# Will this change to a Trainium2 kernel pass its check?

The kernel runs 3 model parts in a row (qformer, siglip, santa) on the 8 cores of one Trainium2 chip. It is written with Tile and Bass and kept as a source tree under src/, which a build step joins into one file. The check builds it, runs it in the instruction-level simulator with the race detector on, and compares the outputs with a reference. The source before the change passes.

## The change

~~~diff
--- a/src/common/attend.py
+++ b/src/common/attend.py
@@ -1,6 +1,7 @@
 from concourse import mybir
 from src.common.arena import BF, F32
 from src.common.matmul import chain
+from src.common.warm import BANK
 ALU = mybir.AluOpType
 ACT = mybir.ActivationFunctionType
 class Rings:
@@ -82,15 +83,20 @@
             weights(step - lead)
         if 0 <= step - lead - 1:
             weigh(step - lead - 1)
+    last = [(rings.rows, read[-1]), (rings.shifted, exped[-1]), (rings.sums, summed[-1]), (rings.outputs, freed[-1])]
+    for banks, mark in last:
+        for bank in banks:
+            if bank != BANK:
+                s.hand(bank, mark)
+    s.hand(k.attn.pT, (pe, pe.n))
+    for t in (k.attn.diag, k.attn.maxes, k.attn.recip):
+        s.hand(t, freed[-1])
     return freed[-1]
 class Scratch:
     def __init__(self, put):
         self.diag, self.pT = put("a_diag", [128, 4, 128], BF), put("a_pT", [128, 24, 128], BF)
         self.maxes, self.recip = put("a_maxes", [128, 8], F32), put("a_recip", [128, 512], F32)
         self.tensors = [self.diag, self.pT, self.maxes, self.recip]
-    def meet(self, s, rings, *more):
-        s.dve.meet(self.diag, self.maxes, self.recip, *rings.rows, *rings.outputs, *more)
-        s.act.meet(self.pT, self.recip, *rings.shifted, *rings.sums)
     def views(self, units, tiles):
         weights = self.pT[:, 0 : units * tiles, :].rearrange("p (u t) q -> p u t q", t=tiles)
         return self.diag, weights, self.maxes, self.recip
--- a/src/common/ffn.py
+++ b/src/common/ffn.py
@@ -13,6 +13,7 @@
                 a = pe.did(ins)
                 act.wait(a)
                 marks.append(act.did(nc.scalar.activation(hid[0:n, m, :], ps[m], ACT.Gelu_apprx_tanh, bias=bias(m))))
+                s.hand(banks[m], marks[-1])
     s.hand(hid, marks[-1])
     return marks
 def down(k, s, w, hid, ready, y, i, blocks, banks):
@@ -33,5 +34,6 @@
         line, copy = (s.dve, nc.vector.tensor_copy) if (turn + i) % 2 else (s.act, nc.scalar.copy)
         line.wait(a)
         marks.append(line.did(copy(out[:, j - lo : j - lo + n, :, :], ps.rearrange("p (j s t) -> p j s t", j=n, t=32))))
+        s.hand(banks[turn], marks[-1])
     s.hand(y.give[i], *marks)
 
--- a/src/common/lines.py
+++ b/src/common/lines.py
@@ -1,7 +1,7 @@
 import re
 class Line:
-    def __init__(self, engine, sem, psum):
-        self.engine, self.sem, self.psum, self.n = engine, sem, psum, 0
+    def __init__(self, engine, sem):
+        self.engine, self.sem, self.n = engine, sem, 0
     def did(self, ins):
         ins.then_inc(self.sem, 1)
         self.n += 1
@@ -9,19 +9,15 @@
     def wait(self, *marks):
         for line, n in marks:
             self.engine.wait_ge(line.sem, n)
-    def meet(self, *tensors):
-        tensors = [self.psum[t] if isinstance(t, int) else t for t in tensors]
-        self.engine.clobber_nop([self.engine.lower_ap(t[:]) for t in tensors])
-        self.engine.drain()
     def settle(self):
         if self.n:
             self.engine.wait_ge(self.sem, self.n)
 class Section:
     def __init__(self, k, name):
         self.k, self.name, self.done, self.handed = k, name, {}, set()
-        nc, psum = k.nc, k.arena.psum
+        nc = k.nc
         engines = {"pe": nc.tensor, "act": nc.scalar, "dve": nc.vector, "pool": nc.gpsimd}
-        self.pe, self.act, self.dve, self.pool = (Line(e, k.sems[n], psum) for n, e in engines.items())
+        self.pe, self.act, self.dve, self.pool = (Line(e, k.sems[n]) for n, e in engines.items())
         self.lines = self.pe, self.act, self.dve, self.pool
     def hand(self, tensor, *marks):
         tensor = self.k.arena.psum[tensor] if isinstance(tensor, int) else tensor
--- a/src/common/norm.py
+++ b/src/common/norm.py
@@ -7,10 +7,6 @@
     def __init__(self, put):
         self.cen, self.out, self.sq = put("n_cen", [128, 288], F32), put("n_out", [128, 288], F32), put("n_sq", [128, 288], BF)
         self.near, self.rstd = put("n_near", [128, 288], BF), put("n_rstd", [128, 32], F32)
-    def meet(self, s, bank, *more):
-        s.dve.meet(self.near, self.cen, self.sq, self.out, self.rstd, bank, *more)
-        s.act.meet(self.rstd, bank + 1)
-        s.pool.meet(self.out, self.cen)
 def total(k, ps, xb, r):
     def make(view):
         out = r[:] if view is None else view
@@ -52,6 +48,8 @@
     a = pe.did(chain(nc, var, [(ones[:], sq[:, j, :]) for j in [*range(own), *range(twice)]]))
     act.wait(a)
     a = act.did(nc.scalar.activation(rstd, var, ACT.Ln, scale=1.0 / (128 * n), bias=k.consts.eps(eps)))
+    s.hand(bank, centered)
+    s.hand(bank + 1, a)
     act.wait(a)
     a = act.did(nc.scalar.activation(rstd, rstd, ACT.Exp, scale=-0.5))
     if fill:
--- a/src/qformer/layer.py
+++ b/src/qformer/layer.py
@@ -17,12 +17,9 @@
     k.x.scatter("mix0", p.mix_got[0][:], p.mix_give[:])
 def first_out(k, p):
     with Section(k, "q_keys") as s:
-        s.pe.meet(4, *MEMORY)
         memory.keys_out(k, s, p, 0, memory.keys(k, s, p, 0, range(4)))
         inputs.turn_own(k, s, p, 3, k.stack2.turn(k, s, 4))
     with Section(k, "q_out0") as s:
-        k.norm.meet(s, 1, 0, p.r, *p.x[0].give, p.xb)
-        s.pe.meet(p.w_o, 0, 1, 2)
         ps, a = project(k, s, lambda c: p.w_o[:, c, :], lambda c: p.mix_got[0][:, c, :], 8, 6, 0)
         marks = []
         def rest(s):
@@ -35,7 +32,6 @@
     k.x.scatter("k", p.kT[:], p.k_give[:])
 def cross_queries(k, p):
     with Section(k, "q_cross_q") as s:
-        s.pe.meet(p.w_cq, 2, 3)
         memory.values(k, s, p, 0)
         memory.values(k, s, p, 1)
         s.hand(p.v_give, (s.act, s.act.n))
@@ -46,15 +42,11 @@
     k.x.scatter("v", p.v[:], p.v_give[:])
 def cross_half(k, p):
     with Section(k, "q_cross") as s:
-        k.attn.meet(s, CROSS, p.mix_give)
-        s.pe.meet(p.kT, 0, 1, 2, 3)
         cross_attention.run(k, s, p)
         warm(k, 12)
     k.x.scatter("mix1", p.mix_got[1][:], p.mix_give[:])
 def second_out(k, p):
     with Section(k, "q_out1") as s:
-        k.norm.meet(s, 1, 0, p.r, *p.x[0].give, p.xb)
-        s.pe.meet(p.w_co, 0, 1, 2)
         ps, a = project(k, s, lambda c: p.w_co[:, c, :], lambda c: p.mix_got[1][:, c, :], 8, 6, 0)
         residual.close(k, s, p, ps, (a,), ("q_g_c", "q_b_c", "q_b_down"), [lambda s: warm(k, 2), lambda s: warm(k, 3)])
         p.b_up.make(k, s, lambda j, m: p.w_up[:, j, 128 * m : 128 * m + 128], 6, "q_b_c", [(0, 3, 128, "q_b_up", 0)], 3)
@@ -63,9 +55,6 @@
     p.x[1].send(k)
 def ffn(k, p):
     with Section(k, "q_ffn") as s:
-        s.pe.meet(p.w_up, *range(5))
-        s.act.meet(p.hid, p.b_up.cols, *p.y.give, 0, 1, 2, 3)
-        s.dve.meet(*p.y.give, 4, 6)
         marks = up(k, s, p.w_up, p.x[1], BLOCKS, p.b_up.col, p.hid, (0, 1, 2))
         k.stack4.turn(k, s, 5)
         down(k, s, p.w_down, p.hid, marks, p.y, 0, BLOCKS, (3, 4))
@@ -76,9 +65,6 @@
         warm(k, 16)
     p.y.send(k, 1)
 def close(k, s, p):
-    k.norm.meet(s, 1, 0, 3, 4, p.r, p.xb, p.y0T)
-    s.act.meet(4)
-    s.pe.meet(*range(5))
     ps, a = p.y.fold(k, s, 0)
     fill = [lambda s: warm(k, 2), lambda s: warm(k, 3), lambda s: warm(k, 4)]
     return residual.close(k, s, p, ps, (a,), ("q_g_m", "q_b_m", None), fill, end=True)
--- a/src/santa/layer.py
+++ b/src/santa/layer.py
@@ -15,24 +15,16 @@
     k.stream.load(p.v_nat, (p.v_nat[80:81, :, 3, :], row), reads=[k.v_rows])
 def queries_half(k, p):
     with Section(k, "t_queries") as s:
-        s.pe.meet(*p.w_q, 4, 5)
-        s.dve.meet(p.q_give, 4, p.b_q.cols)
-        s.act.meet(p.q_give, 5, p.b_q.cols)
         projections.queries(k, s, p)
     k.x.scatter("t_q", p.q_got[:, 0:8, :], p.q_give[:])
 def attention_half(k, p):
     with Section(k, "t_attention") as s:
-        s.dve.meet(k.attn.maxes, k.attn.recip, p.diag, p.mix_give, 0, 1, 2, 6)
-        s.act.meet(p.pT, k.attn.recip, 3, 4, 5)
-        s.pe.meet(p.kT, *range(7))
         attention.run(k, s, p)
         warm(k, 14)
     k.x.gather("t_mix", p.mix_all[:], p.mix_give[:])
 def out_half(k, p):
     nc, ones, ident = k.nc, k.consts.ones, k.consts.ident
     with Section(k, "t_out") as s:
-        s.dve.meet(p.y, 0)
-        s.pe.meet(*p.w_o, 0)
         ps = k.arena.bank(0)[0:96, 0:256]
         nc.tensor.matmul(ps, lhsT=ones[0:1, 0:96], rhs=p.rows[:, 128:384], start=True, stop=False)
         res = p.res_got[:].rearrange("p c (b i) -> p (c b) i", i=2)
--- a/src/schedule.py
+++ b/src/schedule.py
@@ -78,17 +78,18 @@
         qformer.cross_queries(k, p)
         st.after(p.v)
         qformer_load.late(k, p, st)
-        qformer_load.ffn_weights(k, p, st)
         qformer.cross_half(k, p)
         st.after(p.mix_got[1])
-        siglip_load.loads(k, s, st)
+        qformer_load.ffn_weights(k, p, st)
         qformer.second_out(k, p)
         st.after(p.x[1].all[1])
-        siglip_load.rest_weights(k, s, st)
+        siglip_load.loads(k, s, st)
+        siglip_load.up_rest(k, s, st)
         qformer.ffn(k, p)
         pack(k, s)
         st.after(p.y.got[1])
         siglip_load.out_weights(k, s, st, slice(0, 4))
+        siglip_load.down_rest(k, s, st)
         between(k, p, s)
         st.after(s.x[0].all[1])
         siglip_load.out_weights(k, s, st, slice(4, 8))
--- a/src/siglip/layer.py
+++ b/src/siglip/layer.py
@@ -10,16 +10,11 @@
 ALU = mybir.AluOpType
 def attention(k, p):
     with Section(k, "s_attention") as s:
-        k.attn.meet(s, ATTEND, p.mix_give, p.ext_give, p.qk, p.b_pack.cols)
-        s.act.meet(p.qk, p.v, p.b_pack.cols, 5)
-        s.pe.meet(p.w_qkv, 3, 4, 5, 6)
         heads.run(k, s, p)
         warm(k, 14)
     k.x.scatter_heads("s_mix", p.mix_got, p.mix_give, p.ext_give)
 def out(k, p):
     with Section(k, "s_out") as s:
-        k.norm.meet(s, 1, 0, p.r, *p.x[0].give, p.xb)
-        s.pe.meet(*p.w_o, 0, 1, 2)
         ps, a = project(k, s, lambda c: p.w_o[c // 4][:, c % 4, :] if c < 8 else p.w_o[1][:, 4, :], lambda c: p.mix_got[:, c, :], 9, 9, 0)
         residual.middle(k, s, p, ps, a)
         k.nc.scalar.preload_act_table_set("gelu_apprx_tanh_and_others")
@@ -27,12 +22,7 @@
     rest.run(k, p)
 def ffn(k, p):
     with Section(k, "s_ffn") as s:
-        s.pe.meet(p.w_up, *range(4))
-        s.act.meet(p.hid, p.b_up.cols, *p.y.give, *range(6))
-        s.dve.meet(*p.y.give, 6)
         marks = up(k, s, p.w_up, p.x[1], FF_BLOCKS, p.b_up.col, p.hid, range(4))
-        for bank in (1, 2):
-            s.hand(bank, marks[bank])
         down(k, s, p.w_down, p.hid, marks, p.y, 0, FF_BLOCKS, (4, 5, 6))
     p.y.send(k, 0)
     with Section(k, "s_down") as s:
@@ -41,8 +31,6 @@
         warm(k, 12)
     p.y.send(k, 1)
 def close(k, s, p):
-    k.norm.meet(s, 1, 0, p.y1T, p.xb)
-    s.pe.meet(0, 1, 2)
     ps, a = p.y.fold(k, s, 0)
     def tokens(lo, hi):
         s.dve.wait(a)
--- a/src/siglip/load.py
+++ b/src/siglip/load.py
@@ -7,8 +7,9 @@
         st.load(t, (t[:], blocks(k, name)))
 def up_weights(k, p, st):
     st.load(p.w_up, (p.w_up[:], blocks(k, "w_up")[:, :, bass.ds(k.pid * FF, FF)]))
-def rest_weights(k, p, st):
+def up_rest(k, p, st):
     st.load(p.up_rest, (p.up_rest[:], blocks(k, "w_up")[:, :, 8 * FF :]))
+def down_rest(k, p, st):
     st.load(p.down_rest, (p.down_rest[:], k.ins["siglip_w_down"][8 * FF :, :].rearrange("(j p) c -> p j c", p=REST)))
 def down_weights(k, p, st):
     src = k.ins["siglip_w_down"]
--- a/src/siglip/rest.py
+++ b/src/siglip/rest.py
@@ -9,8 +9,6 @@
     nc = k.nc
     cols = lambda i: slice(REST * i, REST * i + REST)
     with Section(k, "s_rest") as s:
-        s.pe.meet(p.up_rest, p.down_rest, 4, 5, 6)
-        s.act.meet(p.hid_rest, p.b_rest.cols, 4, 5)
         for i in range(2):
             ps = k.arena.bank(4 + i)[0:REST, 0:32]
             a = s.pe.did(chain(nc, ps, [(p.up_rest[:, j, cols(i)], p.x[1].own(j)) for j in range(9)]))
~~~

## Review

The diff removes meet from Line in src/common/lines.py, along with its clobber_nop and drain, and keeps wait, settle and Section.hand. The question for this file is what Section does at entry and exit, and which waits remain for a tile whose memory was used by an earlier one.

~~~text
$ cat -n src/common/lines.py | sed -n '1,80p'
1	import re
2	class Line:
3	    def __init__(self, engine, sem, psum):
4	        self.engine, self.sem, self.psum, self.n = engine, sem, psum, 0
5	    def did(self, ins):
6	        ins.then_inc(self.sem, 1)
7	        self.n += 1
8	        return self, self.n
9	    def wait(self, *marks):
10	        for line, n in marks:
11	            self.engine.wait_ge(line.sem, n)
12	    def meet(self, *tensors):
13	        tensors = [self.psum[t] if isinstance(t, int) else t for t in tensors]
14	        self.engine.clobber_nop([self.engine.lower_ap(t[:]) for t in tensors])
15	        self.engine.drain()
16	    def settle(self):
17	        if self.n:
18	            self.engine.wait_ge(self.sem, self.n)
19	class Section:
20	    def __init__(self, k, name):
21	        self.k, self.name, self.done, self.handed = k, name, {}, set()
22	        nc, psum = k.nc, k.arena.psum
23	        engines = {"pe": nc.tensor, "act": nc.scalar, "dve": nc.vector, "pool": nc.gpsimd}
24	        self.pe, self.act, self.dve, self.pool = (Line(e, k.sems[n], psum) for n, e in engines.items())
25	        self.lines = self.pe, self.act, self.dve, self.pool
26	    def hand(self, tensor, *marks):
27	        tensor = self.k.arena.psum[tensor] if isinstance(tensor, int) else tensor
28	        for line, n in marks:
29	            self.done.setdefault((line.sem, n), []).append(tensor[:])
30	        self.handed.add(tensor.name)
31	    def counted(self, sem, total, *tensors):
32	        self.done[(sem, total)] = [t[:] for t in tensors]
33	        self.handed.update(t.name for t in tensors)
34	    def __enter__(self):
35	        self.guard = self.k.tc.tile_critical(name=self.name, done=self.done)
36	        self.guard.__enter__()
37	        return self
38	    def __exit__(self, kind, value, trace):
39	        if kind is None:
40	            tensors = self.k.arena.tensors
41	            for line in self.lines:
42	                if not line.n:
43	                    continue
44	                body = " ".join(str(i) for i in self.k.nc.cur_bb.bb.instructions if str(i.engine) == str(line.engine.engine))
45	                named = dict.fromkeys(re.findall(r"sym_ap\(([^)]*)\)", body))
46	                rest = [tensors[n][:] for n in named if n in tensors and n not in self.handed]
47	                self.done.setdefault((line.sem, line.n), []).extend(rest)
48	        return self.guard.__exit__(kind, value, trace)
~~~

Section passes a dict done to tile_critical, keyed by semaphore and count; a tile handed in the section drops out of the final-count list at lines 46-47. Does src/ keep any meet, three-argument Line or rest_weights that the diff misses, and where are tiles handed and sections opened?

~~~text
$ grep -rnE '\.meet\(|def meet|Line\(|rest_weights|\.hand\(|counted\(|tile_critical|BANK\b|arena\.psum|self\.psum' src
src/schedule.py:87:        siglip_load.rest_weights(k, s, st)
src/common/norm.py:10:    def meet(self, s, bank, *more):
src/common/norm.py:11:        s.dve.meet(self.near, self.cen, self.sq, self.out, self.rstd, bank, *more)
src/common/norm.py:12:        s.act.meet(self.rstd, bank + 1)
src/common/norm.py:13:        s.pool.meet(self.out, self.cen)
src/common/warm.py:1:BANK = 7
src/common/warm.py:7:        k.nc.tensor.matmul(k.arena.bank(BANK), lhsT=k.consts.ones[:], rhs=k.warm.source[:], start=True, stop=True)
src/common/arena.py:12:        self.psum = [nc.alloc_psum_tensor(f"bank{i}", [128, 512], F32) for i in range(8)]
src/common/arena.py:13:        self.tensors = {t.name: t for t in self.psum}
src/common/arena.py:29:        ap = self.psum[i][:]
src/common/lines.py:4:        self.engine, self.sem, self.psum, self.n = engine, sem, psum, 0
src/common/lines.py:12:    def meet(self, *tensors):
src/common/lines.py:13:        tensors = [self.psum[t] if isinstance(t, int) else t for t in tensors]
src/common/lines.py:22:        nc, psum = k.nc, k.arena.psum
src/common/lines.py:24:        self.pe, self.act, self.dve, self.pool = (Line(e, k.sems[n], psum) for n, e in engines.items())
src/common/lines.py:27:        tensor = self.k.arena.psum[tensor] if isinstance(tensor, int) else tensor
src/common/lines.py:31:    def counted(self, sem, total, *tensors):
src/common/lines.py:35:        self.guard = self.k.tc.tile_critical(name=self.name, done=self.done)
src/common/stream.py:19:        with self.k.tc.tile_critical(name=f"load{self.turn}", done={(sem, 16 * len(pieces)): tensors}):
src/common/setup.py:10:        s.counted(sem, 16, c.id32)
src/common/setup.py:13:        s.hand(c.ones, a)
src/common/setup.py:14:        s.hand(k.warm.source, b)
src/common/setup.py:20:            s.counted(sem, 16, t)
src/common/setup.py:26:            s.counted(sem, 16, t)
src/common/setup.py:31:                s.counted(sem, 16 * len(k.stack.parts), k.stack.raw)
src/common/setup.py:45:        s.counted(sem, 16 * len(parts), stack.raw, *[t for t, *_ in extra])
src/common/ffn.py:16:    s.hand(hid, marks[-1])
src/common/ffn.py:36:    s.hand(y.give[i], *marks)
src/common/attend.py:91:    def meet(self, s, rings, *more):
src/common/attend.py:92:        s.dve.meet(self.diag, self.maxes, self.recip, *rings.rows, *rings.outputs, *more)
src/common/attend.py:93:        s.act.meet(self.pT, self.recip, *rings.shifted, *rings.sums)
src/qformer/self_attention.py:39:    s.hand(p.mix_give, a)
src/qformer/layer.py:20:        s.pe.meet(4, *MEMORY)
src/qformer/layer.py:24:        k.norm.meet(s, 1, 0, p.r, *p.x[0].give, p.xb)
src/qformer/layer.py:25:        s.pe.meet(p.w_o, 0, 1, 2)
src/qformer/layer.py:38:        s.pe.meet(p.w_cq, 2, 3)
src/qformer/layer.py:41:        s.hand(p.v_give, (s.act, s.act.n))
src/qformer/layer.py:49:        k.attn.meet(s, CROSS, p.mix_give)
src/qformer/layer.py:50:        s.pe.meet(p.kT, 0, 1, 2, 3)
src/qformer/layer.py:56:        k.norm.meet(s, 1, 0, p.r, *p.x[0].give, p.xb)
(82 lines in all)
~~~

The grep shows schedule.py line 87 as the one call of rest_weights listed, and the diff rewrites it; its list stops at 40 of 82 lines, so meet calls in later files stay unseen. In the schedule, which loads and layers stand in what order, and where are the regions placed?

~~~text
$ cat -n src/schedule.py | sed -n '1,80p'
1	from src.common.arena import BF, F32, Arena
2	from src.common.attend import Scratch
3	from src.common.consts import Consts
4	from src.common.exchange import Exchanges
5	from src.common.lines import Section
6	from src.common.norm import Norm
7	from src.common.rows_out import natural, store
8	from src.common.setup import more_vectors, setup
9	from src.common.stream import Stream
10	from src.common.warm import Warm
11	from src.common.vectors import Columns, Stack
12	from src.qformer import layer as qformer
13	from src.qformer import load as qformer_load
14	from src.qformer.plan import Plan as QformerPlan
15	from src.santa import layer as santa
16	from src.santa import load as santa_load
17	from src.santa import residual as santa_residual
18	from src.santa.plan import Plan as SantaPlan
19	from src.siglip import layer as siglip
20	from src.siglip import load as siglip_load
21	from src.siglip import residual as siglip_residual
22	from src.siglip.pack import pack
23	from src.siglip.plan import Plan as SiglipPlan
24	class Memory:
25	    def __init__(self, a):
26	        self.kept = a.region("kept", 25 * 1024)
27	        self.early = a.region("early", 42752)
28	        self.outs = a.region("outs", 24576)
29	        self.siglip = a.region("siglip", 29120)
30	        self.siglip_out = a.region("siglip_out", 20736)
31	        self.work = a.region("work", 62 * 1024)
32	        self.last = self.work.again(36 * 1024)
33	class State:
34	    def __init__(self, tc, ins, outs):
35	        self.tc, self.nc, self.ins, self.outs = tc, tc.nc, ins, outs
36	        self.arena = Arena(self.nc)
37	        self.memory = m = Memory(self.arena)
38	        put = m.kept.put
39	        self.sems = {n: tc.alloc_semaphore("line_" + n) for n in ("pe", "act", "dve", "pool")}
40	        self.consts, self.norm, self.attn = Consts(self, put), Norm(put), Scratch(put)
41	        self.stack, self.stack2, self.stack3, self.stack4 = (Stack(put, f"stack{i}", n) for i, n in enumerate((3, 19, 39, 100)))
42	        columns = Columns(self.stack, self.stack2, self.stack3, self.stack4)
43	        self.col, self.wide, self.cols, self.col16 = columns.col, columns.wide, columns.cols, columns.col16
44	        self.stream, self.warm = Stream(self), Warm(put, BF)
45	        self.y0_all = self.nc.dram_tensor("y0_all", [256, 768], BF)
46	        self.y1_all = self.nc.dram_tensor("y1_all", [256, 1152], BF)
47	        self.v_rows = self.nc.dram_tensor("v_rows", [12, 128], BF)
48	        self.w_rest = self.nc.dram_tensor("w_rest", [128, 1152], BF)
49	def between(k, p, s):
50	    with Section(k, "q_end") as sec:
51	        a = qformer.close(k, sec, p)
52	        siglip_residual.enter(k, sec, s, p.y0T, a)
53	    s.x[0].send(k)
54	def last(k, s, t):
55	    with Section(k, "s_end") as sec:
56	        santa_residual.enter(k, sec, t, s.y1T, siglip.close(k, sec, s))
57	    t.h.send(k)
58	    k.x.scatter("t_res", t.res_got[:], t.res_give[:].rearrange("p (s f) -> p s f", s=8))
59	def run(tc, ins, outs):
60	    k = State(tc, ins, outs)
61	    m, st = k.memory, k.stream
62	    p, s, t = QformerPlan(m), SiglipPlan(m), SantaPlan(m)
63	    with tc.manual_schedule():
64	        halves = [*p.x, p.y, *s.x, s.y, t.h]
65	        names = ["k", "v", "mix0", "mix1", "y0", "s_mix", "y1", "t_res", "t_q", "t_mix", "t_y", *[n for h in halves for n in h.names()]]
66	        k.x = Exchanges(k, names, [*p.shared(), *s.shared(), *t.shared(), k.y0_all, k.y1_all])
67	        setup(k, p)
68	        qformer_load.first(k, p, st)
69	        qformer.self_half(k, p)
70	        st.after(p.mix_got[0])
71	        qformer_load.cross(k, p, st)
72	        qformer_load.later_vectors(k, k.stack3)
73	        more_vectors(k, "vectors3", k.nc.sync, k.stack3)
74	        qformer.first_out(k, p)
75	        extra = [*siglip_load.vectors(k, k.stack4), *santa_load.vectors(k, t, k.stack4)]
76	        more_vectors(k, "vectors4", k.nc.sync, k.stack4, extra)
77	        siglip_load.out_rest(k, st)
78	        qformer.cross_queries(k, p)
79	        st.after(p.v)
80	        qformer_load.late(k, p, st)
~~~

The grep points to src/common/stream.py line 19, where each load opens its own tile_critical with a count of 16 per piece. Which semaphore does a load take, what does after(tile) make it wait for, and what stands ahead on its queue?

~~~text
$ cat -n src/common/stream.py | sed -n '1,60p'
1	SLOTS = 8
2	RUN = 768
3	def chunks(n, run=RUN):
4	    parts = -(-n // run)
5	    cuts = [n * i // parts for i in range(parts + 1)]
6	    return [slice(a, b) for a, b in zip(cuts, cuts[1:])]
7	class Stream:
8	    def __init__(self, k):
9	        self.k, self.turn, self.gate = k, 0, None
10	        self.ring = [k.tc.alloc_semaphore(f"ring{i}") for i in range(SLOTS)]
11	    def take(self):
12	        self.turn += 1
13	        return self.ring[(self.turn - 1) % SLOTS]
14	    def load(self, tensor, *parts, reads=(), run=RUN, queue=None):
15	        sem, queue = self.take(), queue or self.k.nc.sync
16	        gate, self.gate = self.gate, None
17	        tensors = [t[:] for t in (tensor, gate, *reads) if t is not None]
18	        pieces = [(v[..., c], x[..., c]) for v, x in parts for c in chunks(v.shape[-1], run)]
19	        with self.k.tc.tile_critical(name=f"load{self.turn}", done={(sem, 16 * len(pieces)): tensors}):
20	            if gate is not None:
21	                queue.keepalive_nop([queue.lower_ap(gate[:])])
22	            for view, source in pieces:
23	                queue.dma_start(out=view, in_=source).then_inc(sem, 16)
24	    def after(self, buffer):
25	        self.gate = buffer
~~~

Streaming loads take eight ring semaphores in turn, and after(tile) puts a keepalive_nop only ahead of the next load. schedule.py lines 24-32 place regions, with last carved from work. Neither shows how done or the removed clobber_nop turns into waits. Where does the library define tile_critical, clobber_nop, keepalive_nop and manual_schedule?

~~~text
$ grep -rnE 'def tile_critical|clobber_nop|keepalive_nop|manual_schedule|class .*Critical|critical.*done|done.*critical' lib/concourse
(library or docs, not printed)
~~~

The grep found tile_critical in lib/concourse/tile_rust.pyi at line 849, with related text at lines 667-673 and 1127, and clobber_nop in bass_primitives_rust.pyi at line 180. What does tile_critical promise on entry for tiles its body writes without a nop, and how are done counts waited for?

~~~text
$ cat -n lib/concourse/tile_rust.pyi | sed -n '846,925p'
(library or docs, not printed)
~~~

The stub at tile_rust.pyi lines 849-855 gives the signature, with done mapping a semaphore and value to access patterns, and does not show the entry waits. What do the pages under docs/ say of tile_critical with done, first accesses inside its body, clobber_nop and overwriting a predecessor's memory?

~~~text
$ grep -rnE 'done=|clobber_nop|tile_critical.*(wait|first|semaphore)|critical section.*(wait|reset|clear|first)' docs
(library or docs, not printed)
~~~

The page programming-models/02-tile.md holds the rules at lines 118-180: Tile adds no waits between the instructions of a body, done values count from entry, and lines 149-180 say how ordering is shared. Which accesses in a done section does Tile order itself?

~~~text
$ cat -n docs/trainium-docs/programming-models/02-tile.md | sed -n '134,182p'
(library or docs, not printed)
~~~

02-tile.md lines 153-154 and 168 answer the part on Tile's own order: in a section with done=, Tile holds a body instruction back until prior work on its tensors is finished; in code that is not in a body, and where a body begins and ends, it also orders accesses to tensors that alloc_sbuf_tensor_at put on shared bytes under different names; the kernel has to list true values. Removed meets thus matter less than the new hands. The diff hands ring banks, pT, diag, maxes and recip in attend.py: which engines read these, and does each last mark cover them?

~~~text
$ cat -n src/common/attend.py | sed -n '7,86p'
7	    def __init__(self, rows, shifted, sums, outputs):
8	        self.rows, self.shifted, self.sums, self.outputs = rows, shifted, sums, outputs
9	    def banks(self):
10	        return [*self.rows, *self.shifted, *self.sums, *self.outputs]
11	def attend(k, s, units, tiles, values, scale, rings, scratch, finish, fill=()):
12	    nc, ones, ident = k.nc, k.consts.ones, k.consts.ident
13	    pe, act, dve = s.pe, s.act, s.dve
14	    diag, pT, maxes, recip = scratch
15	    pieces = -(-tiles // 4)
16	    each = tiles // pieces
17	    groups, value_marks = values
18	    fill, read, turned, exped, freed, summed = list(fill), [], [], [], [], []
19	    def maxima(u):
20	        q, keys, ready = units[u]
21	        pe.wait(*ready)
22	        for c in range(pieces):
23	            i = u * pieces + c
24	            if i >= len(rings.rows):
25	                pe.wait(read[i - len(rings.rows)])
26	            ps = k.arena.bank(rings.rows[i % len(rings.rows)])[:, 0 : 128 * each]
27	            a = pe.did(nc.tensor.matmul(ps, lhsT=q, rhs=keys[:, 128 * each * c : 128 * each * (c + 1)], start=True, stop=True))
28	            dve.wait(a)
29	            read.append(dve.did(nc.vector.tensor_reduce(maxes[:, 2 * u + c : 2 * u + c + 1], ps, mybir.AxisListType.X, ALU.max)))
30	        top, a = maxes[:, 2 * u : 2 * u + 1], read[-1]
31	        if pieces == 2:
32	            dve.wait(a)
33	            a = dve.did(nc.vector.tensor_tensor(top, top, maxes[:, 2 * u + 1 : 2 * u + 2], ALU.max))
34	        dve.wait(a)
35	        turned.append(dve.did(nc.vector.tensor_scalar(diag[:, u, :], ident[:], top, -1.0, ALU.mult, ALU.mult)))
36	    def weights(u):
37	        q, keys, _ = units[u]
38	        pe.wait(turned[u])
39	        for c in range(pieces):
40	            i = u * pieces + c
41	            if i >= len(rings.shifted):
42	                pe.wait(exped[i - len(rings.shifted)])
43	            ps = k.arena.bank(rings.shifted[i % len(rings.shifted)])[:, 0 : 128 * each]
44	            shift = diag[:, u, :].unsqueeze(1).broadcast_to([128, each, 128])
45	            nc.tensor.matmul(ps, lhsT=ones[:], rhs=shift, start=True, stop=False)
46	            for t in range(each):
47	                at = 128 * (each * c + t)
48	                ins = nc.tensor.matmul(ps[:, 128 * t : 128 * t + 128], lhsT=keys[:, at : at + 128], rhs=q, start=False, stop=t == each - 1)
49	            a = pe.did(ins)
50	            act.wait(a)
51	            exped.append(act.did(nc.scalar.activation(pT[:, u, each * c : each * (c + 1), :], ps, ACT.Exp, scale=scale)))
52	    def weigh(u):
53	        if u >= len(rings.sums):
54	            pe.wait(summed[u - len(rings.sums)])
55	        if u >= len(rings.outputs):
56	            pe.wait(freed[u - len(rings.outputs)])
57	        total = k.arena.bank(rings.sums[u % len(rings.sums)])[:, 0:128]
58	        for c in range(pieces):
59	            pe.wait(exped[u * pieces + c])
60	            pairs = [(ones[:], pT[:, u, t, :]) for t in range(each * c, each * (c + 1))]
61	            ins = chain(nc, total, pairs, start=c == 0, stop=c == pieces - 1)
62	        a = pe.did(ins)
63	        r = recip[:, 128 * (u % 4) : 128 * (u % 4) + 128]
64	        act.wait(a)
65	        a = act.did(nc.scalar.activation(r, total, ACT.Ln))
66	        summed.append(a)
67	        act.wait(a)
68	        inverse = act.did(nc.scalar.activation(r, r, ACT.Exp, scale=-1.0))
69	        pe.wait(*value_marks)
70	        o = k.arena.bank(rings.outputs[u % len(rings.outputs)])
71	        for rows, cols, value in groups(u):
72	            ins = chain(nc, o[rows, cols], [(value(t), pT[:, u, t, :]) for t in range(tiles)])
73	        a = pe.did(ins)
74	        freed.append(finish(u, o, r, (inverse, a)))
75	    n, lead = len(units), 1 if len(rings.rows) == 2 else 2
76	    for step in range(n + lead + 1):
77	        if step < n:
78	            maxima(step)
79	        if fill:
80	            fill.pop(0)(s)
81	        if 0 <= step - lead < n:
82	            weights(step - lead)
83	        if 0 <= step - lead - 1:
84	            weigh(step - lead - 1)
85	    return freed[-1]
86	class Scratch:
~~~

In attend.py each ring's reads of rows (line 29), shifted (line 51) and sums (line 65) are on one engine, so their last marks cover the ring; freed comes from finish at line 74, unshown. Which functions take PSUM banks, run norm, return finish marks or attend, so that a handed bank has another user in its section?

~~~text
$ grep -rnE '\.bank\([^B]|Rings\(|norm\.(run|make|[a-z]+)\(k|normal|def finish|stack[0-9]?\.turn|[^_]turn\(k|attend\(k|\.fold\(k|cols\.make|project\(k' src
src/common/turn.py:5:    ps = k.arena.bank(bank, BF)[:, 0 : n * rows].rearrange("p (j r) -> p j r", r=rows)
src/common/turn.py:12:    ps = k.arena.bank(bank, BF)[0:cols, 0 : 128 * n]
src/common/norm.py:27:    mean, var = (k.arena.bank(b)[:, 0:width] for b in (bank, bank + 1))
src/common/halves.py:31:        ps = k.arena.bank(bank)[:, 0 : 32 * self.cuts[-1]]
src/common/vectors.py:19:        ps = k.arena.bank(bank, BF)[:, 0 : self.rows]
src/common/ffn.py:7:    ps = [k.arena.bank(banks[m])[0:n, 0:256] for m, n in enumerate(blocks)]
src/common/ffn.py:25:        ps = k.arena.bank(banks[turn])[:, 0 : 256 * n]
src/common/out_proj.py:4:def project(k, s, rows, mix, n_in, nb, bank):
src/common/out_proj.py:5:    ps = k.arena.bank(bank)[:, 0 : nb * 32].rearrange("p (j t) -> p j t", t=32)
src/common/attend.py:11:def attend(k, s, units, tiles, values, scale, rings, scratch, finish, fill=()):
src/common/attend.py:26:            ps = k.arena.bank(rings.rows[i % len(rings.rows)])[:, 0 : 128 * each]
src/common/attend.py:43:            ps = k.arena.bank(rings.shifted[i % len(rings.shifted)])[:, 0 : 128 * each]
src/common/attend.py:57:        total = k.arena.bank(rings.sums[u % len(rings.sums)])[:, 0:128]
src/common/attend.py:70:        o = k.arena.bank(rings.outputs[u % len(rings.outputs)])
src/common/carry.py:9:        ps = k.arena.bank(bank)
src/qformer/self_attention.py:9:def project(k, s, p):
src/qformer/self_attention.py:11:    kps, qps = a.bank(3)[:, 0:256], a.bank(4)[:, 0:256]
src/qformer/self_attention.py:12:    vps = a.bank(5)[:, 0:256].rearrange("p (t c) -> p t c", c=128)
src/qformer/self_attention.py:15:    turned = k.stack.turn(k, s, 6)
src/qformer/self_attention.py:38:    a = attend(k, s, units, 2, (groups, made), SCALE, SELF, k.attn.views(3, 2), heads.finish(k, s, p), fill)
src/qformer/layer.py:15:        work = self_attention.project(k, s, p)
src/qformer/layer.py:16:        self_attention.run(k, s, p, work, lambda s: memory.turn(k, s, p))
src/qformer/layer.py:22:        inputs.turn_own(k, s, p, 3, k.stack2.turn(k, s, 4))
src/qformer/layer.py:26:        ps, a = project(k, s, lambda c: p.w_o[:, c, :], lambda c: p.mix_got[0][:, c, :], 8, 6, 0)
src/qformer/layer.py:43:        s.dve.wait(k.stack3.turn(k, s, 4))
src/qformer/layer.py:58:        ps, a = project(k, s, lambda c: p.w_co[:, c, :], lambda c: p.mix_got[1][:, c, :], 8, 6, 0)
src/qformer/layer.py:70:        k.stack4.turn(k, s, 5)
src/qformer/layer.py:82:    ps, a = p.y.fold(k, s, 0)
src/qformer/plan.py:5:SELF = Rings(rows=(0, 1), shifted=(2, 3), sums=(5,), outputs=(4,))
src/qformer/plan.py:6:CROSS = Rings(rows=(0, 1), shifted=(2, 3), sums=(5,), outputs=(4, 6))
src/qformer/memory.py:7:def turn(k, s, p):
src/qformer/memory.py:14:    nc, ps = k.nc, k.arena.bank(MEMORY[b])
src/qformer/memory.py:24:    ps = k.arena.bank(MEMORY[b])
src/qformer/memory.py:29:    ps = k.arena.bank(MEMORY[b])[:, 0:384]
src/qformer/heads.py:24:def finish(k, s, p):
src/qformer/cross_attention.py:11:    ps = k.arena.bank(3)[:, 0:256]
src/qformer/cross_attention.py:17:    a = attend(k, s, units, 8, (heads.whole(lambda t: p.v[:, t, :]), []), SCALE, CROSS, k.attn.views(3, 8), heads.finish(k, s, p))
src/santa/layer.py:9:        keys.turn(k, s, p, (3, 4, 5, 6))
src/santa/layer.py:36:        ps = k.arena.bank(0)[0:96, 0:256]
src/santa/projections.py:8:    ps = k.arena.bank(2)[:, 0:12]
(58 lines in all)
~~~

Line 27 of src/common/norm.py takes bank and bank + 1 for mean and variance, which the diff now hands at centered and at the Ln mark. The grep shows project using bank 0 beside norm in the qformer sections; its last 18 lines were cut. Which engines read the two norm banks, and does any read come after those marks?

~~~text
$ cat -n src/common/norm.py | sed -n '1,75p'
1	from concourse import mybir
2	from src.common.arena import BF, F32
3	from src.common.matmul import chain
4	ALU = mybir.AluOpType
5	ACT = mybir.ActivationFunctionType
6	class Norm:
7	    def __init__(self, put):
8	        self.cen, self.out, self.sq = put("n_cen", [128, 288], F32), put("n_out", [128, 288], F32), put("n_sq", [128, 288], BF)
9	        self.near, self.rstd = put("n_near", [128, 288], BF), put("n_rstd", [128, 32], F32)
10	    def meet(self, s, bank, *more):
11	        s.dve.meet(self.near, self.cen, self.sq, self.out, self.rstd, bank, *more)
12	        s.act.meet(self.rstd, bank + 1)
13	        s.pool.meet(self.out, self.cen)
14	def total(k, ps, xb, r):
15	    def make(view):
16	        out = r[:] if view is None else view
17	        ins = k.nc.vector.tensor_tensor(out, ps, xb[:], ALU.add)
18	        return (out, ins) if view is None else ins
19	    return make
20	def layer_norm(k, s, x, ready, own, twice, width, eps, gain, bank, cuts, emit, fill=()):
21	    nc, norm, ones = k.nc, k.norm, k.consts.ones
22	    pe, act, dve, pool = s.pe, s.act, s.dve, s.pool
23	    n = own + twice
24	    view = lambda t, m: t[:, 0 : m * width].rearrange("p (j t) -> p j t", t=width)
25	    over = lambda ap, m: ap.unsqueeze(1).broadcast_to([128, m, width])
26	    cen, sq, out, rstd = view(norm.cen, own), view(norm.sq, own), view(norm.out, n), norm.rstd[:, 0:width]
27	    mean, var = (k.arena.bank(b)[:, 0:width] for b in (bank, bank + 1))
28	    fill, near = list(fill), x
29	    if callable(x):
30	        near, total = view(norm.near, own), x
31	        dve.wait(*ready)
32	        pe.wait(dve.did(total(near)))
33	        x, a = total(None)
34	        dve.wait(dve.did(a))
35	    else:
36	        pe.wait(*ready)
37	    if fill:
38	        fill.pop(0)(s)
39	    a = pe.did(chain(nc, mean, [(ones[:], near[:, j, :]) for j in [*range(own), *range(twice)]]))
40	    dve.wait(a)
41	    centered = dve.did(nc.vector.scalar_tensor_tensor(cen, over(mean, own), -1.0 / (128 * n), x, ALU.mult, ALU.add))
42	    pool.wait(centered)
43	    g = pool.did(nc.gpsimd.tensor_tensor(out[:, 0:own, :], cen, gain(0, own), ALU.mult))
44	    if twice:
45	        pool.settle()
46	        g = pool.did(nc.gpsimd.tensor_tensor(out[:, own:n, :], cen[:, 0:twice, :], gain(own, n), ALU.mult))
47	    dve.settle()
48	    a = dve.did(nc.vector.tensor_tensor(sq, cen, cen, ALU.mult))
49	    if fill:
50	        fill.pop(0)(s)
51	    pe.wait(a)
52	    a = pe.did(chain(nc, var, [(ones[:], sq[:, j, :]) for j in [*range(own), *range(twice)]]))
53	    act.wait(a)
54	    a = act.did(nc.scalar.activation(rstd, var, ACT.Ln, scale=1.0 / (128 * n), bias=k.consts.eps(eps)))
55	    act.wait(a)
56	    a = act.did(nc.scalar.activation(rstd, rstd, ACT.Exp, scale=-0.5))
57	    if fill:
58	        fill.pop(0)(s)
59	    dve.wait(a, g)
60	    for lo, hi in zip(cuts, cuts[1:]):
61	        emit(lo, hi, out[:, lo:hi, :], over(rstd, hi - lo))
~~~

In norm.py the mean bank is read at DVE line 41 and the variance bank at ACT line 54, each before its hand. The fill at line 50 runs between these two reads, the fill at line 58 and emit at line 61 after both; the sections q_end and s_end also call enter. Do MEMORY, those calls or the other layer_norm sites use banks 1 and 2 after the hands?

~~~text
$ grep -rnE '^MEMORY|ATTEND =|RINGS? =|layer_norm\(k|carry\(k|turn_own\(k|columns\(k|natural\(k|bank\([0-9]\)|turn_rows\(k|store\(k|[^.]turn\(k, s, .*[0-9]\)|\.make\(k|freed|return s\.(dve|act)\.did|return (dve|act|a)' src
src/schedule.py:97:        natural(k, "y0_rows", p.y0T, p.y0, 6, (3,))
src/schedule.py:117:        natural(k, "y1_rows", s.y1T, s.y1, 9, (6, 7))
src/schedule.py:122:        store(k, k.outs[0], k.y0_all)
src/schedule.py:123:        store(k, k.outs[1], k.y1_all)
src/schedule.py:125:        santa.store(k, t, outs[2])
src/common/norm.py:20:def layer_norm(k, s, x, ready, own, twice, width, eps, gain, bank, cuts, emit, fill=()):
src/common/arena.py:30:        return ap if dtype == F32 else ap.bitcast(dtype)
src/common/rows_out.py:3:def natural(k, name, srcT, nat, n, banks):
src/common/rows_out.py:11:def store(k, out, rows):
src/common/vectors.py:23:        return s.dve.did(k.nc.vector.tensor_copy(self.cols[:], ps))
src/common/attend.py:18:    fill, read, turned, exped, freed, summed = list(fill), [], [], [], [], []
src/common/attend.py:56:            pe.wait(freed[u - len(rings.outputs)])
src/common/attend.py:74:        freed.append(finish(u, o, r, (inverse, a)))
src/common/attend.py:85:    return freed[-1]
src/common/carry.py:18:        return a
src/qformer/self_attention.py:11:    kps, qps = a.bank(3)[:, 0:256], a.bank(4)[:, 0:256]
src/qformer/self_attention.py:12:    vps = a.bank(5)[:, 0:256].rearrange("p (t c) -> p t c", c=128)
src/qformer/layer.py:22:        inputs.turn_own(k, s, p, 3, k.stack2.turn(k, s, 4))
src/qformer/layer.py:60:        p.b_up.make(k, s, lambda j, m: p.w_up[:, j, 128 * m : 128 * m + 128], 6, "q_b_c", [(0, 3, 128, "q_b_up", 0)], 3)
src/qformer/inputs.py:13:def turn_own(k, s, p, bank, vectors):
src/qformer/inputs.py:17:    return s.dve.did(k.nc.vector.tensor_tensor(p.xb[:], ps, k.wide("q_b_o", 32), ALU.add))
src/qformer/plan.py:7:MEMORY = (6, 5)
src/qformer/load.py:10:    own = own_columns(k.pid)
src/qformer/load.py:18:    stack.add("q_b_cq", k.ins["qformer_b_cq"][own_columns(k.act_pid)], 1)
src/qformer/load.py:25:    own = own_columns(k.pid)
src/qformer/load.py:41:    st.load(p.w_cq, (p.w_cq[:], blocks(k, "w_cq")[:, :, own_columns(k.pid)]))
src/qformer/heads.py:31:            return dve.did(nc.vector.tensor_tensor(g[rows, 128 * u : 128 * u + 128], o[rows, 0:128], r[rows, :], ALU.mult))
src/qformer/heads.py:34:        return a
src/qformer/cross_attention.py:7:    a = p.b_cq.make(k, s, lambda j, i: p.w_cq[:, j, :], 6, "q_b_a", [(0, 1, 128, "q_b_cq", 0)], 2)
src/qformer/cross_attention.py:11:    ps = k.arena.bank(3)[:, 0:256]
src/qformer/residual.py:18:    layer_norm(k, s, total(k, ps, p.xb, p.r), ready, 6, 0, 32, 1e-5, lambda lo, hi: wide(gain, 32, lo, hi), 1, cuts, emit, fill)
src/qformer/residual.py:20:        return dve, dve.n
src/santa/layer.py:36:        ps = k.arena.bank(0)[0:96, 0:256]
src/santa/layer.py:48:def store(k, p, out):
src/santa/projections.py:8:    ps = k.arena.bank(2)[:, 0:12]
src/santa/projections.py:12:    ps = k.arena.bank(3)[0:12, 0:128]
src/santa/projections.py:17:    p.b_q.make(k, s, lambda j, i: p.w_q[j // 8][:, j % 8, 128 * i : 128 * i + 128], 16, "t_b_a", [(0, 2, 128, "t_b_q", 0)], 4)
src/santa/attention.py:42:    total, o = k.arena.bank(5)[:, 0:192], k.arena.bank(6)[:, 0:192]
src/santa/residual.py:12:    layer_norm(k, s, y1T[:, :, 0:12], [first], 9, 7, 12, 1e-5, lambda lo, hi: wide("t_g_a", 12, lo, hi), 1, CUTS, emit, fill)
src/build.py:177:        return any(x == b or (x not in seen and needs(x, b, seen)) for x in LOADED[a].strong - {a})
(50 lines in all)
~~~

The printed lines show no MEMORY bank among 1 and 2: plan.py line 7 gives (6, 5). The second layer_norm call listed, santa/residual.py line 12, takes bank 1 and hands again. They did not show the body of make in carry.py or those of enter and emit, nor where ffn_weights and the siglip tiles lie. Those points stay open. Does the changed kernel pass the check?

## Verdict

1. The change deletes each meet (clobber_nop plus drain), hands PSUM banks at earlier counts and attention scratch at PE's or DVE's count alone, and delays weight loads. 2. Lost waits: meet named tiles ahead of their users in the body, readers as well as writers. The Tile page says that with done= a body instruction is held back until prior work on its tensors is finished, and that at a body's edges accesses to tensors which alloc_sbuf_tensor_at put on shared bytes under different names are ordered too. Closed, provided done values are true. 3. attend.py: rows are read by DVE (29), shifted by ACT (51), sums by ACT (65), so the last marks cover them; heads.py 31 shows DVE reading outputs for the qformer. The siglip finish was not read. pT ends at PE's count after line 72. Bank 7 is excluded, since warm writes it. 4. norm.py: mean is read at 41, variance at 54, both before their hands; a second norm on the same banks in one section would add keys, and a bank listed at more than one value counts as released once every such value has come. Open: banks of carry, enter and emit after these hands. 5. ffn.py: each bank is handed at the instruction that reads it, the Gelu activation in up and the copy in down. 6. Loads: stream.py 20-23 puts the gate ahead of the next load's DMAs on that load's queue, sync by default. In trace order ffn_weights, siglip's loads and down_rest move later, while up_rest stays between second_out and qformer.ffn; ffn_weights still precedes second_out, whose layer.py 60 reads w_up. Waits point to earlier traced work, so deadlock is unlikely. Ring counts start at section entry. Placement was not read, so byte sharing stays open; a shorter lifetime likely opens none. 7. Heaviest risk: a bank handed too early; none was found. It likely passes.

Forecast: passes.

## The check

~~~text
tile_stack_qformer_siglip_santa.py: 45 modules, 1509 lines
Relative error of output 0 in the simulator: 3.476e-03
Relative error of output 1 in the simulator: 4.519e-03
Relative error of output 2 in the simulator: 5.263e-03
1 passed
~~~

## What the pass rests on

The changed kernel passed: the three outputs have errors of 3.476e-03, 4.519e-03 and 5.263e-03. The diff's hand in ffn.py down ties each bank's release to the copy that reads it. In the qformer ffn and the section after it, which banks does down take?

~~~text
$ cat -n src/qformer/layer.py | sed -n '40,75p'
40	        s.dve.did(k.nc.vector.tensor_tensor(p.xb[:], p.xb[:], k.wide("q_b_co", 32), ALU.add))
41	        warm(k, 6)
42	    k.x.scatter("v", p.v[:], p.v_give[:])
43	def cross_half(k, p):
44	    with Section(k, "q_cross") as s:
45	        cross_attention.run(k, s, p)
46	        warm(k, 12)
47	    k.x.scatter("mix1", p.mix_got[1][:], p.mix_give[:])
48	def second_out(k, p):
49	    with Section(k, "q_out1") as s:
50	        ps, a = project(k, s, lambda c: p.w_co[:, c, :], lambda c: p.mix_got[1][:, c, :], 8, 6, 0)
51	        residual.close(k, s, p, ps, (a,), ("q_g_c", "q_b_c", "q_b_down"), [lambda s: warm(k, 2), lambda s: warm(k, 3)])
52	        p.b_up.make(k, s, lambda j, m: p.w_up[:, j, 128 * m : 128 * m + 128], 6, "q_b_c", [(0, 3, 128, "q_b_up", 0)], 3)
53	        warm(k, 18)
54	        k.nc.scalar.preload_act_table_set("gelu_apprx_tanh_and_others")
55	    p.x[1].send(k)
56	def ffn(k, p):
57	    with Section(k, "q_ffn") as s:
58	        marks = up(k, s, p.w_up, p.x[1], BLOCKS, p.b_up.col, p.hid, (0, 1, 2))
59	        k.stack4.turn(k, s, 5)
60	        down(k, s, p.w_down, p.hid, marks, p.y, 0, BLOCKS, (3, 4))
61	    p.y.send(k, 0)
62	    with Section(k, "q_down") as s:
63	        down(k, s, p.w_down, p.hid, [], p.y, 1, BLOCKS, (6,))
64	        k.nc.scalar.preload_act_table_set("natural_log_exp_and_others")
65	        warm(k, 16)
66	    p.y.send(k, 1)
67	def close(k, s, p):
68	    ps, a = p.y.fold(k, s, 0)
69	    fill = [lambda s: warm(k, 2), lambda s: warm(k, 3), lambda s: warm(k, 4)]
70	    return residual.close(k, s, p, ps, (a,), ("q_g_m", "q_b_m", None), fill, end=True)
~~~

The hunks of src/common/ffn.py in the diff hand the banks of up and down. What is the order of PE chains, waits and copies in down, and does the body of down itself wait for a bank that an earlier section used?

~~~text
$ cat -n src/common/ffn.py | sed -n '1,40p'
1	from concourse import mybir
2	from src.common.halves import spans
3	from src.common.matmul import chain
4	ACT = mybir.ActivationFunctionType
5	def up(k, s, w, x, blocks, bias, hid, banks):
6	    nc, pe, act = k.nc, s.pe, s.act
7	    ps = [k.arena.bank(banks[m])[0:n, 0:256] for m, n in enumerate(blocks)]
8	    marks = []
9	    for part, (lo, hi) in enumerate(spans(x.cuts)):
10	        for m, n in enumerate(blocks):
11	            ins = chain(nc, ps[m], [(w[:, j, 128 * m : 128 * m + n], x.block(j)) for j in range(lo, hi)], start=not part, stop=bool(part))
12	            if part:
13	                a = pe.did(ins)
14	                act.wait(a)
15	                marks.append(act.did(nc.scalar.activation(hid[0:n, m, :], ps[m], ACT.Gelu_apprx_tanh, bias=bias(m))))
16	                s.hand(banks[m], marks[-1])
17	    s.hand(hid, marks[-1])
18	    return marks
19	def down(k, s, w, hid, ready, y, i, blocks, banks):
20	    nc, pe = k.nc, s.pe
21	    lo, hi = spans(y.cuts)[i]
22	    out = y.give[i][:].rearrange("p s (j t) -> p j s t", t=32)
23	    marks = []
24	    for turn, j in enumerate(range(lo, hi, 2)):
25	        n = min(2, hi - j)
26	        ps = k.arena.bank(banks[turn])[:, 0 : 256 * n]
27	        for e in range(n):
28	            for m, rows in enumerate(blocks):
29	                if ready and not turn and not e:
30	                    pe.wait(ready[m])
31	                at = 128 * (j + e)
32	                ins = nc.tensor.matmul(ps[:, 256 * e : 256 * e + 256], lhsT=w[0:rows, m, at : at + 128], rhs=hid[0:rows, m, :], start=m == 0, stop=m == len(blocks) - 1)
33	        a = pe.did(ins)
34	        line, copy = (s.dve, nc.vector.tensor_copy) if (turn + i) % 2 else (s.act, nc.scalar.copy)
35	        line.wait(a)
36	        marks.append(line.did(copy(out[:, j - lo : j - lo + n, :, :], ps.rearrange("p (j s t) -> p j s t", j=n, t=32))))
37	        s.hand(banks[turn], marks[-1])
38	    s.hand(y.give[i], *marks)
~~~

In ffn.py down, the code puts no wait on an earlier user of a bank ahead of the matmuls at line 32; line 30 waits for ready alone. In the qformer, down takes (3, 4) and then (6,), so no bank repeats at once. Which banks do siglip's ffn and down sections take, and does one follow another directly on PE?

~~~text
$ cat -n src/siglip/layer.py | sed -n '15,55p'
15	    k.x.scatter_heads("s_mix", p.mix_got, p.mix_give, p.ext_give)
16	def out(k, p):
17	    with Section(k, "s_out") as s:
18	        ps, a = project(k, s, lambda c: p.w_o[c // 4][:, c % 4, :] if c < 8 else p.w_o[1][:, 4, :], lambda c: p.mix_got[:, c, :], 9, 9, 0)
19	        residual.middle(k, s, p, ps, a)
20	        k.nc.scalar.preload_act_table_set("gelu_apprx_tanh_and_others")
21	    p.x[1].send(k)
22	    rest.run(k, p)
23	def ffn(k, p):
24	    with Section(k, "s_ffn") as s:
25	        marks = up(k, s, p.w_up, p.x[1], FF_BLOCKS, p.b_up.col, p.hid, range(4))
26	        down(k, s, p.w_down, p.hid, marks, p.y, 0, FF_BLOCKS, (4, 5, 6))
27	    p.y.send(k, 0)
28	    with Section(k, "s_down") as s:
29	        down(k, s, p.w_down, p.hid, [], p.y, 1, FF_BLOCKS, (1, 2))
30	        k.nc.scalar.preload_act_table_set("natural_log_exp_and_others")
31	        warm(k, 12)
32	    p.y.send(k, 1)
33	def close(k, s, p):
34	    ps, a = p.y.fold(k, s, 0)
35	    def tokens(lo, hi):
36	        s.dve.wait(a)
37	        return s.dve.did(k.nc.vector.tensor_tensor(p.y1T[:, :, lo:hi], ps[:, :, lo:hi], p.xb[:, :, lo:hi], ALU.add))
38	    return tokens
~~~

Siglip rest aside, s_ffn line 25 takes banks 0 to 3 and line 26 takes 4 to 6; s_down takes 1 and 2, whose Gelu reads in up PE already waited for through ready, so early hands there likely show nothing. The load order is the sharper point: who loads, places and reads w_up?

~~~text
$ grep -rnE '\bw_up\b|def ffn_weights' src/qformer
src/qformer/layer.py:52:        p.b_up.make(k, s, lambda j, m: p.w_up[:, j, 128 * m : 128 * m + 128], 6, "q_b_c", [(0, 3, 128, "q_b_up", 0)], 3)
src/qformer/layer.py:58:        marks = up(k, s, p.w_up, p.x[1], BLOCKS, p.b_up.col, p.hid, (0, 1, 2))
src/qformer/plan.py:23:        self.w_up = p("w_up", [128, 6, 384], BF)
src/qformer/load.py:48:def ffn_weights(k, p, st):
src/qformer/load.py:49:    st.load(p.w_up, (p.w_up[:], blocks(k, "w_up")))
~~~

The diff keeps ffn_weights in schedule.py ahead of second_out, and line 52 of qformer/layer.py reads p.w_up there. The plan file that the grep of Rings pointed to, src/qformer/plan.py, places the qformer tiles. Did another tile hold the bytes of w_up before it is loaded, so that an early read would find that tensor's data?

~~~text
$ cat -n src/qformer/plan.py | sed -n '1,45p'
1	from src.common.arena import BF, F32
2	from src.common.attend import Rings
3	from src.common.carry import Carried
4	from src.common.halves import Gathered, Scattered
5	SELF = Rings(rows=(0, 1), shifted=(2, 3), sums=(5,), outputs=(4,))
6	CROSS = Rings(rows=(0, 1), shifted=(2, 3), sums=(5,), outputs=(4, 6))
7	MEMORY = (6, 5)
8	CUTS = (0, 3, 6)
9	class Plan:
10	    def __init__(self, m):
11	        p = m.early.put
12	        self.x_nat = [p("x_nat0", [96, 768], BF), p("x_nat1", [80, 768], BF), p("x_nat2", [80, 768], BF)]
13	        self.x_own = p("x_own", [32, 768], BF)
14	        self.mem_nat = p("mem_nat", [128, 1408], BF)
15	        self.w_ck, self.w_cv = ([p(f"{n}{half}", [128, 11, 384], BF) for half in (0, 1)] for n in ("w_ck", "w_cv"))
16	        p = m.outs.put
17	        self.w_o, self.w_co = (p(n, [128, 8, 768], BF) for n in ("w_o", "w_co"))
18	        p = m.kept.put
19	        self.y0T = p("y0T", [128, 6, 32], BF)
20	        self.y0 = p("y0", [32, 768], BF)
21	        p = m.work.put
22	        self.w_q, self.w_k, self.w_v, self.w_cq = (p(n, [128, 6, 128], BF) for n in ("w_q", "w_k", "w_v", "w_cq"))
23	        self.w_up = p("w_up", [128, 6, 384], BF)
24	        self.w_down = p("w_down", [128, 3, 768], BF)
25	        self.xT = p("xT", [128, 6, 256], BF)
26	        self.memT = p("memT", [128, 11, 128], BF)
27	        self.row_v, self.rows = p("q_row_v", [1, 128], BF), p("q_rows", [1, 768 * 2], BF)
28	        self.masked_bias = p("masked_bias", [128, 2], F32)
29	        self.b_cq, self.b_up = Carried(p, "c_b_cq", 1), Carried(p, "c_b_up", 3)
30	        self.qz = p("qz", [128, 3, 128], BF)
31	        self.kT = p("kT", [128, 8, 128], BF)
32	        self.v = p("v", [128, 8, 128], BF)
33	        self.kT_self = p("kT_self", [128, 256], BF)
34	        self.v_self = p("v_self", [128, 2, 128], BF)
35	        self.k_give, self.v_give = p("k_give", [128, 8, 128], BF), p("v_give", [128, 8, 128], BF)
36	        self.mix_give = p("mix_give", [128, 8, 32], BF)
37	        self.mix_got = [p(f"mix_got{n}", [128, 8, 32], BF) for n in (0, 1)]
38	        self.xb = p("xb", [128, 6, 32], F32)
39	        self.r = p("r", [128, 6, 32], F32)
40	        x0 = Gathered(p, "x0", CUTS, 32)
41	        self.x = [x0, Gathered(p, "x1", CUTS, 32, x0.give)]
42	        self.hid = p("hid", [128, 3, 256], BF)
43	        self.y = Scattered(p, "y", (0, 4, 6))
44	    def shared(self):
45	        return [self.kT, self.v, *self.mix_got, *self.x[0].all, *self.x[1].all, *self.y.got]
~~~

The last lines answer who touches w_up: load.py line 49 loads it, plan.py line 23 places it in work, and layer.py lines 52 and 58 read it. No earlier holder of its bytes was shown. The patch exchanges two neighbouring calls in schedule.py. Does second_out then read w_up before any load was traced?

The change delays ffn_weights from before cross_half to just before second_out. Its safety rests on that last place: section q_out1 calls b_up.make with p.w_up (layer.py line 52), and by the Tile page a body instruction of a section with done= is held back until prior work on its tensors is finished. With ffn_weights after second_out no earlier load of w_up exists, so no wait for that load is made, and the matmuls of b_up.make should read bytes of w_up that nothing has loaded. The load itself would instead wait for that read.

~~~diff
--- a/src/schedule.py
+++ b/src/schedule.py
@@ -80,8 +80,8 @@
         qformer_load.late(k, p, st)
         qformer.cross_half(k, p)
         st.after(p.mix_got[1])
+        qformer.second_out(k, p)
         qformer_load.ffn_weights(k, p, st)
-        qformer.second_out(k, p)
         st.after(p.x[1].all[1])
         siglip_load.loads(k, s, st)
         siglip_load.up_rest(k, s, st)
~~~

Bad read: the build likely succeeds, and the simulator then stops at a matmul of b_up.make in section q_out1 that reads uninitialized bytes of w_up, likely on all 8 cores.

~~~text
tile_stack_qformer_siglip_santa.py: 45 modules, 1509 lines
E   concourse.bass_interp.WorkerFailure: Worker process crashed during simulation: 4 (exit code 1), 6 (exit code 1), 7 (exit code 1), 8 (exit code 1)
E   Worker 4 raised RuntimeError: Attempt to read data for sbuf tensor timed_kernel/w_up_137 (id: 50) accessed memory that's uninitialized [len(self.mem_ids) = 142]
E   caused by RuntimeError: in instruction I-1131: OpDebugInfo(OpDebugInfoData { op_name: None, tensorizer_id: None, filename: Some("tile_stack_qformer_siglip_santa.py"), lineno: Some(47), bass_funcname: Some("common_matmul__chain"), kernel_name: Some("test_tile_stack_qformer_siglip_santa:timed_kernel"), 
E   (The other workers' errors are in this exception's `raised`, and on stderr.)
1 failed
~~~

## Why

In src/schedule.py the change moves ffn_weights from before cross_half to directly before second_out. It loads w_up, which b_up.make reads in section q_out1, so the load is still traced ahead of that reader, and the kernel passed. By the page 02-tile.md, Tile holds a body instruction of a section with done= back until prior work on its tensors is finished; the kernel has to list true values. With the two calls exchanged, worker 4 raised an uninitialized read of w_up in common_matmul__chain. The runs do not isolate the removed meets, the earlier hands or the other load moves, which passed together. In these runs the kernel held with ffn_weights traced before second_out, whether before cross_half or after it, and failed with ffn_weights traced after second_out.

Read before the verdict: src/common/lines.py:1-80, src/schedule.py:1-80, src/common/stream.py:1-60, lib/concourse/tile_rust.pyi:846-925, docs/trainium-docs/programming-models/02-tile.md:134-182, src/common/attend.py:7-86, src/common/norm.py:1-75.
